# Will this change to a Trainium2 kernel pass its check?

The kernel runs 3 model parts in a row (persimmon, moonl, qwen317) on the 8 cores of one Trainium2 chip. It is written with Tile and Bass and kept as a source tree under src/, which a build step joins into one file. The check builds it, runs it in the instruction-level simulator with the race detector on, and compares the outputs with a reference. The source before the change passes.

## The change

~~~diff
--- a/src/common/exchange.py
+++ b/src/common/exchange.py
@@ -36,27 +36,35 @@
         for lo, hi, tile in chunks:
             last = ex.gather(tile[:], own[:, lo * n : hi * n])
     return chunks, last
-def to_rank0(ctx, stream, slot, mine, whole, behind=None, then=lambda: None):
+def to_rank0(ctx, stream, pieces, whole, behind=None, then=lambda: None):
     tc = ctx.tc
     with tc.collective(replica_groups=GROUP, shared_outs=[whole], sems=1, stream=stream) as cc:
         (got,) = cc.sems
         for arm in tc.SwitchCoreId([mybir.EngineType.Pool], n=128):
-            rank = arm.logical % CORES
+            rank, sent = arm.logical % CORES, []
             if rank:
                 peer = get_cc_xor_peer_info(arm.logical, rank)
-                send = cc.remote_dma(slot(rank), mine, remote_sem=got, pid=peer.peer_pid, routing_id=peer.peer_routing_id,
-                                     dma_engine_mask=peer.peer_dma_mask)
+                for slot, mine in pieces:
+                    sent.append(cc.remote_dma(slot(rank), mine, remote_sem=got, pid=peer.peer_pid, routing_id=peer.peer_routing_id,
+                                              dma_engine_mask=peer.peer_dma_mask))
             else:
                 total = sum(bin(get_cc_xor_peer_info(arm.logical + r, r).peer_dma_mask).count("1") for r in range(1, CORES))
                 cc.wait_entry_barrier(synchronizes=[whole])
-                send = ctx.nc.gpsimd.dma_start(out=slot(0), in_=mine)
-                cc.wait_inc(got, total, acquire=[whole])
+                for slot, mine in pieces:
+                    sent.append(ctx.nc.gpsimd.dma_start(out=slot(0), in_=mine))
+                cc.wait_inc(got, total * len(pieces), acquire=[whole])
                 then()
-            if behind is not None:
+            for send in sent if behind is not None else ():
                 order.after(ctx, send, behind, "others have the DMA engines")
-def publish(ctx, n, mine, tiles, behind):
-    whole = ctx.nc.dram_tensor(f"whole_{n}", [tiles, CORES, OWN, mine.shape[-1]], BF)
+def publish(ctx, name, n, y, blocks, behind=None):
+    count = sum(hi - lo for lo, hi in blocks)
+    whole, at, pieces, stores = ctx.nc.dram_tensor(f"whole_{name}", [count, CORES, OWN, y.shape[-1]], BF), 0, [], []
+    for lo, hi in blocks:
+        part = whole[at : at + hi - lo]
+        one = hi - lo == 1
+        pieces.append((lambda rank, part=part, one=one: part[0, rank] if one else part[:, rank], y[OWN * lo : OWN * hi, :]))
+        stores.append((ctx.outs[n][128 * lo : 128 * hi, :], part.rearrange("i r j f -> (i r j) f")))
+        at += hi - lo
     flat = whole[:, :, :, :].rearrange("i r j f -> (i r j) f")
-    to_rank0(ctx, f"publish_{n}", lambda rank: whole[:, rank, :, :], mine, flat, behind,
-             lambda: ctx.nc.gpsimd.dma_start(out=ctx.outs[n][:, :], in_=flat))
+    to_rank0(ctx, f"publish_{name}", pieces, flat, behind, lambda: [ctx.nc.gpsimd.dma_start(out=out, in_=in_) for out, in_ in stores])
 
--- a/src/common/places.py
+++ b/src/common/places.py
@@ -40,16 +40,16 @@
     "m_mixT": (2, A + 30), "m_one": (1 / 32, *(A + 55 + i / 32 for i in range(16))), "m_sq": (1, A + 38),
     "m_x3": (6, A + 32), "m_n3": (3, A + 39), "m_h3": (2, A + 42), "m_h3_all": (7.5, W + 88.5, W + 91, W + 96),
     "m_hid": (5, A + 44), "m_th": (1.25, A + 10, A + 11.25), "m_gate": (1.25, A + 12.5, A + 13.75),
-    "m_part": (3, A + 55, A + 58), "m_arrived": (3, A, A + 3, A + 6, A + 16, A + 19), "m_y1": (3, W + 116),
+    "m_part": (3, A + 55, A + 58, W + 103.5, W + 88.5), "m_arrived": (3, A, A + 3, A + 6, A + 16, A + 19), "m_y1": (3, W + 116),
 }
 QWEN = {
     "k_past": (4, A + 10, W + 106.5, W + 84, W + 110.5), "v_past": (16, W),
     "q_kT": (8, W + 16, A + 24), "q_w_qkv": (16, W + 60), "q_w_o": (8, W + 76),
     "q_sums": (1 / 32, A + 61), "q_sq": (1, A + 22.5), "q_n": (4, W + 119), "q_hT_own": (0.5, W + 123), "q_hT": (4, W + 24),
     "q_h": (4, W + 31), "q_part": (1, W + 35), "q_arrived": (8, W + 36), "q_y2": (1, W + 44), "q_one": (0.125, W + 45),
-    "q_qk": (1, W + 45.125), "q_u": (1, W + 46.125), "q_t": (1, W + 47.125), "q_sq2": (1, W + 48.125), "q_qkv": (0.75, W + 49.125),
-    "q_qm": (1, W + 50), "q_p": (1, W + 51), "q_pT": (1, W + 52), "q_dot": (0.5, W + 53), "q_fresh": (0.0625, W + 53.5),
-    "q_mix": (0.125, W + 53.625),
+    "q_qk": (1, W + 45.125), "q_u": (1, W + 46.125), "q_t": (1, W + 28), "q_sq2": (1, W + 29), "q_qkv": (0.75, W + 30),
+    "q_qm": (1, A + 10), "q_p": (1, A + 11), "q_pT": (1, A + 12), "q_dot": (0.5, A + 13), "q_fresh": (0.0625, A + 13.5),
+    "q_mix": (0.125, A + 13.625),
 }
 PLACES = CONST | PERSIMMON | MOONL | QWEN
 
--- a/src/moonl/down.py
+++ b/src/moonl/down.py
@@ -1,12 +1,17 @@
 from src.common.arena import Banks
 from src.common.exchange import Exchange
 from src.common.pipeline import Pipeline
-from src.common.types import ALU, BF, ENGINES, F32, OWN, P
+from src.common.types import ALU, BF, F32, OWN, P
 from src.moonl import config as c
-ORDER = (4, 0, 1, 2, 3)
-def tile(ctx, plan, i, pipe, ring):
-    nc, part, banks = ctx.nc, ctx.tile("m_part", [P, c.WIDTH], BF), [ring.next([P, 512], F32) for _ in range(c.WIDTH // 512)]
-    with pipe.section() as s:
+FIRST = c.TILES - 1
+def begin(ctx, plan):
+    plan.arrived = {i: ctx.tile("m_arrived", [P, c.WIDTH], BF) for i in range(c.TILES)}
+    plan.y, plan.parts = ctx.tile("m_y1", [c.MY_TOKENS, c.WIDTH], BF), {}
+    plan.pipe, plan.ring, plan.sums = Pipeline(ctx, "m_down"), Banks(ctx, "m_down", (0, 1, 2)), Banks(ctx, "m_sum", [6])
+def tile(ctx, plan, i):
+    nc, part = ctx.nc, ctx.tile("m_part", [P, c.WIDTH], BF)
+    banks = [plan.ring.next([P, 512], F32) for _ in range(c.WIDTH // 512)]
+    with plan.pipe.section() as s:
         for a, y in enumerate(banks):
             cols = slice(512 * a, 512 * a + 512)
             for k in range(c.HT):
@@ -17,35 +22,18 @@
             s.add(engine, nc.scalar.mul(part[:, cols], y[:], 0.5) if engine == "act" else nc.vector.tensor_scalar_mul(part[:, cols], y[:], 0.5))
         s.finish([plan.hid, plan.w_down], "full")
         s.finish([part, *banks], "act", "dve")
-    return part
-def collect(ctx, plan, tiles, ring, chunks=range(c.WIDTH // 512), done=None):
-    n = c.MY_TOKENS
-    lo, hi = OWN * min(tiles), OWN * (max(tiles) + 1)
-    for a in (512 * k for k in chunks):
-        y = ring.next([n, 512], F32)
+    plan.parts[i] = part
+def send(ctx, plan, stream, tiles):
+    with Exchange(ctx, [plan.arrived[i][:] for i in tiles], stream) as ex:
+        for i in tiles:
+            ex.scatter(plan.arrived[i][:], plan.parts[i][:], "R (S j) f -> S (R j) f", j=OWN)
+def collect(ctx, plan, tiles, done=lambda a: None):
+    n, lo, hi = c.MY_TOKENS, 32 * (OWN * min(tiles) // 32), OWN * (max(tiles) + 1)
+    for a in range(0, c.WIDTH, 512):
+        y = plan.sums.next([n, 512], F32)
         for t, i in enumerate(tiles):
             ctx.nc.tensor.matmul(y[:], ctx.const.pick_i[:, i, :n], plan.arrived[i][:, a : a + 512], start=t == 0,
                                  stop=t == len(tiles) - 1)
         ctx.nc.vector.tensor_tensor(plan.y[lo:hi, a : a + 512], y[lo:hi, :], plan.x3[lo:hi, a : a + 512], ALU.add)
-        if done:
-            done(a // 512)
-def run(ctx, plan, squares, normed, send):
-    plan.arrived = {i: ctx.tile("m_arrived", [P, c.WIDTH], BF) for i in ORDER}
-    plan.y = ctx.tile("m_y1", [c.MY_TOKENS, c.WIDTH], BF)
-    pipe, ring, sums = Pipeline(ctx, "m_down"), Banks(ctx, "m_down", range(6)), Banks(ctx, "m_sum", [6])
-    def scatter(ex, i, part):
-        ex.scatter(plan.arrived[i][:], part[:], "R (S j) f -> S (R j) f", j=OWN)
-    first, *rest = ORDER
-    with ctx.tc.manual_schedule(engines=ENGINES):
-        with Exchange(ctx, [plan.arrived[first][:]], "m_first") as ex:
-            scatter(ex, first, tile(ctx, plan, first, pipe, ring))
-        parts = [tile(ctx, plan, rest[0], pipe, ring)]
-        collect(ctx, plan, [first], sums, done=squares)
-        normed()
-        parts.append(tile(ctx, plan, rest[1], pipe, ring))
-        send()
-        with Exchange(ctx, [plan.arrived[i][:] for i in rest], "m_down") as ex:
-            for n, i in enumerate(rest):
-                scatter(ex, i, parts[n] if n < 2 else tile(ctx, plan, i, pipe, ring))
-    return [lambda k=k: collect(ctx, plan, rest, sums, (k,)) for k in range(c.WIDTH // 512)]
+        done(a // 512)
 
--- a/src/qwen317/out.py
+++ b/src/qwen317/out.py
@@ -17,7 +17,7 @@
                              start=False, stop=d == 1)
     part = ctx.tile("q_part", [P, 512], BF)
     nc.scalar.copy(part[:], ps[:])
-    exchange.to_rank0(ctx, "out", lambda r: plan.parts[:, r, :], part[:], plan.parts[:])
+    exchange.to_rank0(ctx, "out", [(lambda r: plan.parts[:, r, :], part[:])], plan.parts[:])
 def store(ctx, plan):
     nc = ctx.nc
     y = Banks(ctx, "q_y2", [0]).next([P, 512], F32)
--- a/src/schedule.py
+++ b/src/schedule.py
@@ -2,7 +2,6 @@
 from src.common.arena import Banks
 from src.common.types import ENGINES
 from src.moonl import attention as m_attention
-from src.moonl import config as m
 from src.moonl import down as m_down
 from src.moonl import latent
 from src.moonl import loads as m_loads
@@ -79,35 +78,42 @@
     ctx.stream.hold(plan.hg_arrived)
     q_loads.values(ctx, after)
     m_up.run(ctx, plan)
-    exchange.publish(ctx, 0, plan.y0[:], p.TILES, plan.hg_arrived)
+    exchange.publish(ctx, "0", 0, plan.y0, [(0, p.TILES)], plan.hg_arrived)
     ctx.stage()
+    return lambda: [q_loads.turn_keys(ctx, after, quarter, keys[quarter], Banks(ctx, "kT", [5, 7])) for quarter in (2, 3)]
+def moonl_ends_and_qwen(ctx, before, plan, turn_keys):
     ctx.const.log_and_exp(ctx)
-    def normed():
-        take.normed(ctx, after, plan.y)
-        for quarter in (2, 3):
-            q_loads.turn_keys(ctx, after, quarter, keys[quarter], Banks(ctx, "kT", [7]))
-    sums = m_down.run(ctx, plan, lambda a: take.squares(ctx, after, plan.y, a), normed, lambda: take.send(ctx, after))
-    ctx.stage()
-    return sums
-def qwen(ctx, before, plan, sums):
+    m_down.begin(ctx, before)
     with ctx.tc.manual_schedule(engines=ENGINES):
+        m_down.tile(ctx, before, m_down.FIRST)
+        m_down.send(ctx, before, "m_first", (m_down.FIRST,))
+        m_down.tile(ctx, before, 0)
+        m_down.collect(ctx, before, (m_down.FIRST,), lambda a: take.squares(ctx, plan, before.y, a))
+        take.normed(ctx, plan, before.y)
+        m_down.tile(ctx, before, 1)
+        take.send(ctx, plan)
+        m_down.send(ctx, before, "m_down", (0, 1))
+        turn_keys()
         out.begin(ctx, plan, before.y)
         take.copies(ctx, plan)
         ps = q_heads.project(ctx, plan)
-        sums[0]()
+        m_down.tile(ctx, before, 2)
         q_heads.norm_and_turn(ctx, plan, ps)
-        sums[1]()
         s = q_attention.scores(ctx, plan)
-        sums[2]()
+        m_down.tile(ctx, before, 3)
+        m_down.send(ctx, before, "m_down_2", (2, 3))
+        m_down.collect(ctx, before, (0, 1))
         q_attention.softmax(ctx, plan, s)
         q_attention.mix(ctx, plan)
         out.send(ctx, plan)
-        warm.pe(ctx, 14, plan.w_o[:, 0, :512])
+        warm.pe(ctx, 6, plan.w_o[:, 0, :512])
+        m_down.collect(ctx, before, (2, 3))
         out.store(ctx, plan)
-    exchange.publish(ctx, 1, before.y[:], m.TILES, plan.arrived)
+    exchange.publish(ctx, "1_a", 1, before.y, [(0, 2), (4, 5)])
+    exchange.publish(ctx, "1_b", 1, before.y, [(2, 4)])
 def run(ctx):
     first, second = Persimmon(), Moonl()
     finish, third = persimmon(ctx, first, second)
-    sums = moonl(ctx, second, third, finish)
-    qwen(ctx, second, third, sums)
+    turn_keys = moonl(ctx, second, third, finish)
+    moonl_ends_and_qwen(ctx, second, third, turn_keys)
 
~~~

## Review

The diff moves nine q_ entries of src/common/places.py and adds two places for m_part. From that hunk: what does the full table put at A + 10 to A + 14, at W + 24 to W + 31, and at W + 88.5 and W + 103.5?

~~~text
$ cat -n src/common/places.py | sed -n '1,60p'
1	SBUF_KB = 207.5
2	W, A = 16.5, 145.0
3	def _const(byte, size):
4	    return (size / 1024, byte / 1024)
5	CONST = {
6	    "ident": _const(0, 256), "mask": _const(256, 256), "ones": _const(512, 256), "pick": _const(768, 32),
7	    "vec": _const(800, 480), "eps": (32 / 1024, 1280 / 1024, 1312 / 1024), "own16": _const(1344, 32), "own": _const(1376, 192),
8	    "source": _const(9248, 64), "vec_rows": _const(1632, 256), "vec_raw": _const(1888, 256), "pick_i": _const(2848, 1152),
9	    "stats": (160 / 1024, *((2144 + 160 * i) / 1024 for i in range(4))),
10	    "rows": _const(4000, 4096),
11	    "x_own": _const(8096, 4096),
12	    "q_raw": _const(8096, 1024), "own_row": _const(9120, 64), "head": _const(9184, 32), "head_block": _const(9216, 32),
13	    "table": _const(12192, 3072), "swing": _const(15264, 1536),
14	    "m_turn_k": _const(12192, 512), "m_turn_q": _const(12704, 512), "m_cs": _const(13216, 256),
15	    "q_table": _const(13472, 2048), "of_batch": _const(15520, 1024),
16	}
17	PERSIMMON = {
18	    "w_qkv_in": (24, W + 24), "w_qkv": (24, W),
19	    "w_o": (16, *(W + 24 + 16 * a for a in range(4))),
20	    "w_up": (16, *(W + 88.5 + 16 * m for m in range(2))),
21	    "w_down": (8, W, W + 8, W + 16, W + 120.5),
22	    "h": (24, A), "b_qkv": (1.5, A + 59.5), "bias": (1.5, W + 124.5), "moments": (1 / 32, A + 56.5), "first_moments": (1 / 32, A + 56.625, A + 56.6875), "all_moments": (1 / 4, A + 56.75), "x_mine": (4, A + 47), "b_col": (1, A + 57),
23	    "x": (4, *(W + 88.5 + 4 * i for i in range(6))), "n1": (4, *(W + 112.5 + 4 * i for i in range(3))),
24	    "qT": (6, A + 24), "kT": (3, A + 30), "v": (3, A + 33), "sq": (2, A + 36), "qn": (2, A + 38, A + 40), "turned": (1, A + 42, A + 43),
25	    "tmp": (2, A + 44), "p": (1.5, A + 47, A + 48.5, A + 50), "pT": (1.5, A + 51.5, A + 53, A + 54.5),
26	    "one": (1 / 32, *(A + 56 + i / 32 for i in range(16))), "mix_out": (3, A + 56.5), "mix_in": (3, A + 59.5),
27	    "cs": (0.5, A + 46), "gains": (0.5, A + 46.5),
28	    "x1": (8, A + 24), "n2": (4, A + 32), "h2": (3, A + 36), "h2_all": (9, A, A + 3, A + 9, A + 15),
29	    "hid": (12, A + 39), "relu": (1.5, A + 51, A + 52.5, A + 54), "y0": (4, A + 51),
30	    "part": (6, A + 56, A + 32), "arrived": (6, *(A + 6 * a for a in range(4))),
31	}
32	MOONL = {
33	    "m_w_q": (54, W + 24), "m_w_kv": (10.5, W + 78),
34	    "m_w_lift": (18, W + 88.5), "m_w_kT": (9, W + 106.5),
35	    "m_w_o": (12, W, W + 12, A + 39),
36	    "m_w_gu": (24, W + 24), "m_w_down": (12, W + 48),
37	    "m_n1": (3, W + 115.5), "m_h": (2, W + 118.5), "m_lat_own": (1, W + 120.5), "m_lat": (5, A), "m_latT": (5, A + 5),
38	    "m_qT": (2, A + 10), "m_rot": (1.5, A + 12), "m_t1": (3, A + 13.5), "m_t2": (3, W + 121.5), "m_rotT": (1, W + 124.5),
39	    "m_qL": (5.75, A + 32), "m_p": (1.25, A + 56, A + 57.25, A + 58.5), "m_pT": (2, A + 18, A + 20), "m_mixL": (5.75, A + 24),
40	    "m_mixT": (2, A + 30), "m_one": (1 / 32, *(A + 55 + i / 32 for i in range(16))), "m_sq": (1, A + 38),
41	    "m_x3": (6, A + 32), "m_n3": (3, A + 39), "m_h3": (2, A + 42), "m_h3_all": (7.5, W + 88.5, W + 91, W + 96),
42	    "m_hid": (5, A + 44), "m_th": (1.25, A + 10, A + 11.25), "m_gate": (1.25, A + 12.5, A + 13.75),
43	    "m_part": (3, A + 55, A + 58), "m_arrived": (3, A, A + 3, A + 6, A + 16, A + 19), "m_y1": (3, W + 116),
44	}
45	QWEN = {
46	    "k_past": (4, A + 10, W + 106.5, W + 84, W + 110.5), "v_past": (16, W),
47	    "q_kT": (8, W + 16, A + 24), "q_w_qkv": (16, W + 60), "q_w_o": (8, W + 76),
48	    "q_sums": (1 / 32, A + 61), "q_sq": (1, A + 22.5), "q_n": (4, W + 119), "q_hT_own": (0.5, W + 123), "q_hT": (4, W + 24),
49	    "q_h": (4, W + 31), "q_part": (1, W + 35), "q_arrived": (8, W + 36), "q_y2": (1, W + 44), "q_one": (0.125, W + 45),
50	    "q_qk": (1, W + 45.125), "q_u": (1, W + 46.125), "q_t": (1, W + 47.125), "q_sq2": (1, W + 48.125), "q_qkv": (0.75, W + 49.125),
51	    "q_qm": (1, W + 50), "q_p": (1, W + 51), "q_pT": (1, W + 52), "q_dot": (0.5, W + 53), "q_fresh": (0.0625, W + 53.5),
52	    "q_mix": (0.125, W + 53.625),
53	}
54	PLACES = CONST | PERSIMMON | MOONL | QWEN
~~~

The table answers: q_qm to q_mix now lie at A + 10 to A + 13.75, inside k_past's place A + 10 to A + 14; q_t, q_sq2 and q_qkv lie between q_hT (ends W + 28) and q_h (W + 31); m_w_down holds W + 48 to W + 60; m_part's new places lie at W + 88.5, over m_h3_all's, and W + 103.5. From the diff's last hunk: what stands before the reordered calls in src/schedule.py?

~~~text
$ cat -n src/schedule.py | sed -n '1,80p'
1	from src.common import exchange, warm
2	from src.common.arena import Banks
3	from src.common.types import ENGINES
4	from src.moonl import attention as m_attention
5	from src.moonl import config as m
6	from src.moonl import down as m_down
7	from src.moonl import latent
8	from src.moonl import loads as m_loads
9	from src.moonl import oproj as m_oproj
10	from src.moonl import query
11	from src.moonl import up as m_up
12	from src.moonl.plan import Plan as Moonl
13	from src.persimmon import attention, down, heads, ln1, ln2, loads, oproj, up
14	from src.persimmon import config as p
15	from src.persimmon.plan import Plan as Persimmon
16	from src.qwen317 import attention as q_attention
17	from src.qwen317 import heads as q_heads
18	from src.qwen317 import loads as q_loads
19	from src.qwen317 import out, take
20	from src.qwen317.plan import Plan as Qwen
21	def persimmon(ctx, plan, after):
22	    loads.x(ctx, plan, (0,))
23	    loads.qkv(ctx, plan)
24	    loads.mine(ctx, plan)
25	    loads.x(ctx, plan, (1,))
26	    ctx.const.first(ctx)
27	    heads.load_tables(ctx, plan, slice(0, 1))
28	    loads.biases(ctx, plan)
29	    attention.run(ctx, plan, oproj.begin(ctx, plan))
30	    loads.up(ctx, plan)
31	    loads.down(ctx, plan)
32	    ctx.stage()
33	    ctx.const.blocks(ctx)
34	    oproj.run(ctx, plan)
35	    ln2.run(ctx, plan)
36	    ctx.stream.hold(plan.hg_arrived)
37	    m_loads.q(ctx, after)
38	    up.run(ctx, plan)
39	    m_loads.lift(ctx, after)
40	    ctx.stage()
41	    m_loads.tables(ctx, after)
42	    q_loads.masks(ctx, later := Qwen())
43	    q_loads.tables(ctx, later)
44	    finish = down.run(ctx, plan, lambda a: moonl_begins(ctx, plan, after, a), lambda a: load_ahead(ctx, plan, after, a))
45	    ctx.stage()
46	    return finish, later
47	def load_ahead(ctx, before, plan, a):
48	    if a:
49	        ctx.stream.hold(before.sent[a])
50	        m_loads.o(ctx, plan, a - 1)
51	    if a == 1:
52	        m_loads.turn_lift(ctx, plan)
53	def moonl_begins(ctx, before, plan, a):
54	    plan.y0 = before.y
55	    if a < latent.CHUNKS:
56	        latent.squares(ctx, plan, a)
57	    if a == latent.CHUNKS - 1:
58	        latent.norm(ctx, plan)
59	def moonl(ctx, plan, after, finish_before):
60	    latent.turn_own(ctx, plan)
61	    latent.project(ctx, plan)
62	    query.run(ctx, plan)
63	    finish_before()
64	    ctx.stream.hold(plan.lat_arrived)
65	    keys = [q_loads.keys(ctx, quarter) for quarter in range(4)]
66	    m_loads.mlp(ctx, plan)
67	    q_loads.weights(ctx, after)
68	    latent.turn_all(ctx, plan)
69	    m_attention.run(ctx, plan)
70	    m_attention.lift(ctx, plan)
71	    ctx.stage()
72	    m_oproj.run(ctx, plan)
73	    ctx.stage()
74	    ring = Banks(ctx, "kT", [2, 3])
75	    for quarter in (0, 1):
76	        q_loads.turn_keys(ctx, after, quarter, keys[quarter], ring)
77	    ctx.stage()
78	    q_loads.gain(ctx, after)
79	    ctx.stream.hold(plan.hg_arrived)
80	    q_loads.values(ctx, after)
~~~

From the diff's use of ctx.tile, Banks and the place table: does src/common/arena.py release an old tile when a new one takes its bytes or bank?

~~~text
$ cat -n src/common/arena.py | sed -n '1,80p'
1	from contextlib import ExitStack
2	from src.common.places import PLACES, SBUF_KB
3	KB = 1024
4	BANK = 2 * KB
5	SIZE = {"bfloat16": 2, "float32": 4}
6	class Arena:
7	    def __init__(self, tc):
8	        self.stack, self.count, self.turns = ExitStack(), 0, {}
9	        self.sb = self.stack.enter_context(tc.sbuf_pool(name="arena", bufs=1))
10	        self.ps = self.stack.enter_context(tc.psum_pool(name="banks", bufs=1))
11	    def _tag(self, name):
12	        self.count += 1
13	        return f"{name}_{self.count}"
14	    def tile(self, name, shape, dtype):
15	        size, *slots = PLACES[name]
16	        turn = self.turns[name] = self.turns.get(name, -1) + 1
17	        offset, need = int(slots[turn % len(slots)] * KB), SIZE[dtype.name]
18	        for n in shape[1:]:
19	            need *= n
20	        assert need <= size * KB and offset + need <= SBUF_KB * KB and offset % 32 == 0, (name, need, size, offset)
21	        return self.sb.tile(shape, dtype, name=name, tag=self._tag(name), offset=offset)
22	    def bank(self, name, shape, dtype, bank):
23	        return self.ps.tile(shape, dtype, name=name, tag=self._tag(name), offset=bank * BANK)
24	    def close(self):
25	        self.stack.close()
26	class Banks:
27	    def __init__(self, ctx, name, banks):
28	        self.mem, self.name, self.banks, self.turn = ctx.mem, name, list(banks), 0
29	    def next(self, shape, dtype):
30	        bank = self.banks[self.turn % len(self.banks)]
31	        self.turn += 1
32	        return self.mem.bank(self.name, shape, dtype, bank)
~~~

Arena shows each tile gets a fresh tag at a fixed offset and its turn cycles through the listed places; a replaced tile's release rests with Tile. The schedule shows quarters 0 and 1 turned before the diff's hunk. From the diff's softmax and mix calls: which banks, tiles and engines do the attention functions use, and what do they read?

~~~text
$ cat -n src/qwen317/attention.py | sed -n '1,75p'
1	from src.common import evac
2	from src.common.arena import Banks
3	from src.common.types import ACT, ALU, AX, BF, F32, P
4	from src.qwen317 import config as c
5	def scores(ctx, plan):
6	    nc, one = ctx.nc, plan.one
7	    ps = Banks(ctx, "q_qT", [5]).next([P, c.ROWS], BF)
8	    nc.tensor.transpose(ps[:], plan.qkv[:, 0, :], ctx.const.ident[:])
9	    qm = ctx.tile("q_qm", [P, c.BATCH, c.PAIR], BF)
10	    nc.vector.tensor_tensor(qm[:], ps[:, : c.PAIR].unsqueeze(1).broadcast_to([P, c.BATCH, c.PAIR]), plan.of_batch[:], ALU.mult)
11	    s = Banks(ctx, "q_s", [1]).next([c.ROWS, c.PAST], F32)
12	    for b in range(c.BATCH):
13	        g = b % c.GROUPS
14	        nc.tensor.matmul(s[32 * g : 32 * g + 32, :], qm[:, b, :], plan.kT[b // 8][:, b % 8, :], start=b < c.GROUPS,
15	                         stop=b >= c.BATCH - c.GROUPS)
16	    dot = ctx.tile("q_dot", [c.ROWS, c.HEAD], F32)
17	    nc.vector.tensor_tensor(dot[:], plan.qkv[:, 0, :], plan.qkv[:, 1, :], ALU.mult)
18	    nc.vector.reduce_sum(one[:, 12:13], dot[:], axis=AX.X)
19	    return s
20	def softmax(ctx, plan, s):
21	    nc, one = ctx.nc, plan.one
22	    plan.p, plan.fresh = ctx.tile("q_p", [c.ROWS, c.PAST], BF), ctx.tile("q_fresh", [c.ROWS, c.PAIR], BF)
23	    nc.vector.reduce_max(one[:, 13:14], s[:], axis=AX.X)
24	    nc.vector.tensor_scalar(one[:, 14:15], one[:, 13:14], one[:, 12:13], -1.0, ALU.max, ALU.mult)
25	    nc.scalar.activation(plan.p[:], s[:], ACT.Exp, bias=one[:, 14:15], scale=1.0, accum_out=one[:, 15:16])
26	    nc.scalar.activation(one[:, 16:17], one[:, 12:13], ACT.Exp, bias=one[:, 14:15], scale=1.0)
27	    nc.vector.tensor_tensor(one[:, 17:18], one[:, 15:16], one[:, 16:17], ALU.add)
28	    nc.vector.reciprocal(one[:, 18:19], one[:, 17:18])
29	    nc.vector.tensor_scalar_mul(plan.p[:], plan.p[:], one[:, 18:19])
30	    nc.vector.tensor_scalar(plan.fresh[:], plan.own_row[:], one[:, 16:17], one[:, 18:19], ALU.mult, ALU.mult)
31	def mix(ctx, plan):
32	    nc = ctx.nc
33	    ps, pT = Banks(ctx, "q_pT", [7]).next([P, c.ST, c.ROWS], BF), ctx.tile("q_pT", [P, c.ST, c.ROWS], BF)
34	    for k in range(c.ST):
35	        nc.tensor.transpose(ps[:, k, :], plan.p[:, 128 * k : 128 * k + 128], ctx.const.ident[:])
36	    evac.copy(ctx, pT[:], ps[:])
37	    out = Banks(ctx, "q_mix", [5]).next([P, 2, c.BATCH], F32)
38	    nc.tensor.matmul(out[:].rearrange("p d b -> p (d b)"), plan.qkv[:, 2, :], plan.fresh[:], start=True, stop=False)
39	    by_head = pT[:].rearrange("p k (g d b) -> p k g d b", g=c.GROUPS, d=2)
40	    for b in range(c.BATCH):
41	        for k in range(c.ST):
42	            nc.tensor.matmul(out[:, :, b], plan.v_past[:, b, k, :], by_head[:, k, b % c.GROUPS, :, b], start=False,
43	                             stop=b == c.BATCH - 1 and k == c.ST - 1)
44	    plan.mix = ctx.tile("q_mix", [P, 3 * c.BATCH], BF)
45	    nc.gpsimd.memset(plan.mix[:, c.PAIR :], 0.0)
46	    evac.copy(ctx, plan.mix[:, : c.PAIR], out[:].rearrange("p d b -> p (d b)"))
~~~

From the diff's ring constructions on banks 0, 1, 2 and 6, and 5 and 7 for kT: which banks does each other user name in src/?

~~~text
$ grep -rnE 'Banks\(|\.bank\(|PSUM|warm\.pe|def pe' src
src/qwen317/attention.py:7:    ps = Banks(ctx, "q_qT", [5]).next([P, c.ROWS], BF)
src/qwen317/attention.py:11:    s = Banks(ctx, "q_s", [1]).next([c.ROWS, c.PAST], F32)
src/qwen317/attention.py:33:    ps, pT = Banks(ctx, "q_pT", [7]).next([P, c.ST, c.ROWS], BF), ctx.tile("q_pT", [P, c.ST, c.ROWS], BF)
src/qwen317/attention.py:37:    out = Banks(ctx, "q_mix", [5]).next([P, 2, c.BATCH], F32)
src/qwen317/take.py:21:    spread, ps = plan.n[OWN, :].rearrange("t (p k) -> t k p", k=c.KT), Banks(ctx, "q_hT", [7]).next([P, c.KT, c.BATCH], BF)
src/qwen317/heads.py:6:    ps = Banks(ctx, "q_qkv", [4]).next([c.ROWS, 4, c.HEAD], F32)
src/qwen317/out.py:7:    plan.part_ps, plan.parts = Banks(ctx, "q_o", [3]).next([P, 512], F32), ctx.tile("q_arrived", [P, CORES, 512], BF)
src/qwen317/out.py:23:    y = Banks(ctx, "q_y2", [0]).next([P, 512], F32)
src/moonl/latent.py:22:    turn.with_gain(ctx, Banks(ctx, "m_turn", [6, 7]), plan.n1, lambda k: plan.h[:, k, :], "moonl_g_a")
src/moonl/latent.py:25:    ps = Banks(ctx, "m_kv", [0]).next([n, c.LAT + c.ROT], F32)
src/moonl/latent.py:39:    plan.latT, ring = ctx.tile("m_latT", [P, c.LT + 1, c.TOKENS], BF), Banks(ctx, "m_latT", [6, 7])
src/moonl/down.py:35:    pipe, ring, sums = Pipeline(ctx, "m_down"), Banks(ctx, "m_down", range(6)), Banks(ctx, "m_sum", [6])
src/moonl/query.py:7:    plan.qT, ring = ctx.tile("m_qT", [P, c.HEADS, n], BF), Banks(ctx, "m_q", [4, 5])
src/moonl/query.py:16:    rot, ring = ctx.tile("m_rot", [n, c.HEADS, c.ROT], BF), Banks(ctx, "m_rot", [1, 2])
src/moonl/query.py:26:    ps = Banks(ctx, "m_rotT", [3]).next([P, c.PAIRS, n], BF)
src/moonl/query.py:32:    plan.qL, ring = ctx.tile("m_qL", [P, c.LT, c.TILES, 2, c.PAIRS, 16], BF), Banks(ctx, "m_qL", [0, 1, 2, 4, 5])
src/moonl/up.py:9:    ring = Banks(ctx, "m_gu", range(2, 2 + RING))
src/moonl/attention.py:33:    one_bank, two_banks = Banks(ctx, "m_s", [0, 1, 2, 3]), Banks(ctx, "m_s2", [0, 2])
src/moonl/attention.py:34:    ps_t, ps_m, waiting, pTs = Banks(ctx, "m_pT", [4, 5]), Banks(ctx, "m_mix", [6, 7]), [], {}
src/moonl/attention.py:65:    plan.mixT, ring = ctx.tile("m_mixT", [P, c.HEADS, n], BF), Banks(ctx, "m_lift", [0, 2])
src/moonl/loads.py:41:    plan.w_kT, ring = ctx.tile("m_w_kT", [P, c.HEADS, c.LAT], BF), Banks(ctx, "m_kT", [7, 6])
src/moonl/oproj.py:10:    ring = Banks(ctx, "m_x3", [4, 5, 6])
src/moonl/oproj.py:36:    turn.with_gain(ctx, Banks(ctx, "m_turn3", [0, 1]), rows, lambda k: own[:, k * n : k * n + n], "moonl_g_m", step=2)
src/schedule.py:21:def persimmon(ctx, plan, after):
src/schedule.py:74:    ring = Banks(ctx, "kT", [2, 3])
src/schedule.py:88:            q_loads.turn_keys(ctx, after, quarter, keys[quarter], Banks(ctx, "kT", [7]))
src/schedule.py:105:        warm.pe(ctx, 14, plan.w_o[:, 0, :512])
src/common/warm.py:4:def pe(ctx, count, values):
src/common/warm.py:5:    ps = Banks(ctx, "warm", [BANK]).next([P, 512], F32)
src/common/arena.py:32:        return self.mem.bank(self.name, shape, dtype, bank)
src/common/consts.py:60:        turned = ctx.mem.bank("vecT", [P, count], BF, 7)
src/persimmon/down.py:30:    pipe, ring, sums = Pipeline(ctx, "down"), Banks(ctx, "down", range(6)), Banks(ctx, "sum", [6])
src/persimmon/ln2.py:26:    warm.pe(ctx, 8, values)
src/persimmon/ln2.py:28:    own, ring = ctx.tile("h2", [P, c.KT * n], BF), Banks(ctx, "turn2", [6, 7])
src/persimmon/ln2.py:30:    warm.pe(ctx, 7, values)
src/persimmon/up.py:10:    ring = Banks(ctx, "up", range(RING))
src/persimmon/attention.py:33:    ps_qk, ps_v, ps_t, ps_m = (Banks(ctx, name, [bank]) for name, bank in (("qk", 0), ("v", 1), ("turn", 6), ("mix", 7)))
src/persimmon/attention.py:34:    one_bank, two_banks, ps_ln = Banks(ctx, "s", [2, 3, 4]), Banks(ctx, "s2", [2, 4]), Banks(ctx, "ln1", [5])
src/persimmon/attention.py:35:    early, waiting, turned_p, turned, normed = Banks(ctx, "ln1", [2, 3, 4, 5]), [], [], {}, {}
src/persimmon/attention.py:53:        warm.pe(ctx, 20, plan.xs[0][:, :512])
(43 lines in all)
~~~

The same reordering puts take.normed, take.send and take.copies among the m_down tiles. From those names in the diff: which tiles, banks, engines and stream does src/qwen317/take.py use?

~~~text
$ cat -n src/qwen317/take.py | sed -n '1,70p'
1	from src.common import exchange, norms
2	from src.common.arena import Banks
3	from src.common.types import ACT, ALU, BF, CORES, F32, P
4	from src.qwen317 import config as c
5	OWN = slice(64, 80)
6	def squares(ctx, plan, y1, a):
7	    if a == 0:
8	        plan.sums = ctx.tile("q_sums", [P, 8], F32)
9	    sq = ctx.tile("q_sq", [P, 512], BF)
10	    ctx.nc.scalar.activation(sq[OWN, :], y1[OWN, 512 * a : 512 * a + 512], ACT.Square, accum_out=plan.sums[OWN, a : a + 1])
11	def normed(ctx, plan, y1):
12	    nc, s = ctx.nc, plan.sums
13	    nc.vector.scalar_tensor_tensor(s[OWN, 3:4], s[OWN, 0:1], 2.0, s[OWN, 1:2], ALU.mult, ALU.add)
14	    nc.vector.tensor_tensor(s[OWN, 4:5], s[OWN, 3:4], s[OWN, 2:3], ALU.add)
15	    norms.inverse_root(ctx, s[OWN, 5:6], s[OWN, 4:5], c.EPS, 1.0 / c.WIDTH, OWN)
16	    n = plan.n = ctx.tile("q_n", [P, c.WIDTH], BF)
17	    nc.vector.tensor_scalar_mul(n[OWN, : c.BEFORE], y1[OWN, :], s[OWN, 5:6])
18	    nc.vector.tensor_copy(n[OWN, c.BEFORE :], n[OWN, : c.WIDTH - c.BEFORE])
19	def send(ctx, plan):
20	    nc = ctx.nc
21	    spread, ps = plan.n[OWN, :].rearrange("t (p k) -> t k p", k=c.KT), Banks(ctx, "q_hT", [7]).next([P, c.KT, c.BATCH], BF)
22	    for k in range(c.KT):
23	        nc.tensor.transpose(ps[:, k, :], spread[:, k, :], ctx.const.ident[OWN, OWN])
24	    own, plan.hT = ctx.tile("q_hT_own", [P, c.KT * c.BATCH], BF), ctx.tile("q_hT", [P, CORES, c.KT * c.BATCH], BF)
25	    nc.vector.tensor_copy(own[:], ps[:].rearrange("p k b -> p (k b)"))
26	    plan.arrived = exchange.gather(ctx, "take", plan.hT[:], own[:])
27	def copies(ctx, plan):
28	    plan.h = ctx.tile("q_h", [P, c.KT, c.ROWS], BF)
29	    got = plan.hT[:, c.SOURCE, :].rearrange("p (k b) -> p k b", b=c.BATCH)
30	    for lo, engine in ((0, ctx.nc.vector.tensor_copy), (8, ctx.nc.scalar.copy)):
31	        out = plan.h[:, lo : lo + 8, :].rearrange("p k (r b) -> p k r b", b=c.BATCH)
32	        engine(out, got[:, lo : lo + 8, :].unsqueeze(2).broadcast_to([P, 8, c.ROWS // c.BATCH, c.BATCH]))
~~~

The lines show s taken on bank 1 in scores (line 11) and read in softmax (lines 23 and 25), while the diff puts m_down.tile for tile 3, ring banks 0, 1, 2, between the two. take.send uses bank 7 (line 21). From arena.py's offset argument: how do the docs treat a tile allocated over one that is read later?

~~~text
$ grep -rnE 'overlap|released|release.*(last|implicit|auto)|deadlock|offset=' docs
(library or docs, not printed)
~~~

Bank 1 remains the doubt raised by the diff and attention.py lines 11 and 23. From arena.py's pool tile calls with an offset: where in lib/ is the overlap or the release of a tile placed at a given offset decided?

~~~text
$ grep -rnE 'overlap|def release|use.after|deadlock|offset: int' lib/concourse
(library or docs, not printed)
~~~

The docs grep pointed to docs/trainium-docs/programming-models/02-tile.md lines 48 to 65, which say that tiles with offsets may overlap and that Tile adds waits at the first write. The lib grep did not show where that is decided. From there: what becomes of a read of the older tile, such as s in bank 1, issued after the newer tile's first write?

~~~text
$ cat -n docs/trainium-docs/programming-models/02-tile.md | sed -n '36,74p'
(library or docs, not printed)
~~~

From the diff's use of c.WIDTH // 512 in down.py: how does src/moonl/down.py build and finish each tile before the change, and on which engines?

~~~text
$ cat -n src/moonl/down.py | sed -n '1,51p'
1	from src.common.arena import Banks
2	from src.common.exchange import Exchange
3	from src.common.pipeline import Pipeline
4	from src.common.types import ALU, BF, ENGINES, F32, OWN, P
5	from src.moonl import config as c
6	ORDER = (4, 0, 1, 2, 3)
7	def tile(ctx, plan, i, pipe, ring):
8	    nc, part, banks = ctx.nc, ctx.tile("m_part", [P, c.WIDTH], BF), [ring.next([P, 512], F32) for _ in range(c.WIDTH // 512)]
9	    with pipe.section() as s:
10	        for a, y in enumerate(banks):
11	            cols = slice(512 * a, 512 * a + 512)
12	            for k in range(c.HT):
13	                last = nc.tensor.matmul(y[:], plan.hid[:, k, i].rearrange("p r j -> p (r j)"), plan.w_down[:, k, cols],
14	                                        start=k == 0, stop=k == c.HT - 1)
15	            engine = ("act", "dve")[(a + i) % 2]
16	            s.wait(engine, "full", s.add("full", last))
17	            s.add(engine, nc.scalar.mul(part[:, cols], y[:], 0.5) if engine == "act" else nc.vector.tensor_scalar_mul(part[:, cols], y[:], 0.5))
18	        s.finish([plan.hid, plan.w_down], "full")
19	        s.finish([part, *banks], "act", "dve")
20	    return part
21	def collect(ctx, plan, tiles, ring, chunks=range(c.WIDTH // 512), done=None):
22	    n = c.MY_TOKENS
23	    lo, hi = OWN * min(tiles), OWN * (max(tiles) + 1)
24	    for a in (512 * k for k in chunks):
25	        y = ring.next([n, 512], F32)
26	        for t, i in enumerate(tiles):
27	            ctx.nc.tensor.matmul(y[:], ctx.const.pick_i[:, i, :n], plan.arrived[i][:, a : a + 512], start=t == 0,
28	                                 stop=t == len(tiles) - 1)
29	        ctx.nc.vector.tensor_tensor(plan.y[lo:hi, a : a + 512], y[lo:hi, :], plan.x3[lo:hi, a : a + 512], ALU.add)
30	        if done:
31	            done(a // 512)
32	def run(ctx, plan, squares, normed, send):
33	    plan.arrived = {i: ctx.tile("m_arrived", [P, c.WIDTH], BF) for i in ORDER}
34	    plan.y = ctx.tile("m_y1", [c.MY_TOKENS, c.WIDTH], BF)
35	    pipe, ring, sums = Pipeline(ctx, "m_down"), Banks(ctx, "m_down", range(6)), Banks(ctx, "m_sum", [6])
36	    def scatter(ex, i, part):
37	        ex.scatter(plan.arrived[i][:], part[:], "R (S j) f -> S (R j) f", j=OWN)
38	    first, *rest = ORDER
39	    with ctx.tc.manual_schedule(engines=ENGINES):
40	        with Exchange(ctx, [plan.arrived[first][:]], "m_first") as ex:
41	            scatter(ex, first, tile(ctx, plan, first, pipe, ring))
42	        parts = [tile(ctx, plan, rest[0], pipe, ring)]
43	        collect(ctx, plan, [first], sums, done=squares)
44	        normed()
45	        parts.append(tile(ctx, plan, rest[1], pipe, ring))
46	        send()
47	        with Exchange(ctx, [plan.arrived[i][:] for i in rest], "m_down") as ex:
48	            for n, i in enumerate(rest):
49	                scatter(ex, i, parts[n] if n < 2 else tile(ctx, plan, i, pipe, ring))
50	    return [lambda k=k: collect(ctx, plan, rest, sums, (k,)) for k in range(c.WIDTH // 512)]
~~~

The count of banks per m_down tile rests on c.WIDTH in the diff, and the size of s on c.PAST and c.ROWS in attention.py line 11. What values do the config files give c.WIDTH and c.PAST?

~~~text
$ grep -rnE '^ *(WIDTH|TILES|MY_TOKENS|PAST|ROWS|BANK|HT|ST|BATCH|OWN|EARLY|[A-Z, ]*WIDTH[A-Z, ]*|[A-Z, ]*PAST[A-Z, ]*)\b.*=' src
src/qwen317/config.py:1:BATCH, WIDTH, HEAD, PAST, HEADS_A_KEY = 16, 2048, 128, 512, 2
src/qwen317/config.py:6:ST = PAST // 128
src/qwen317/config.py:9:ROWS = GROUPS * PAIR
src/qwen317/take.py:5:OWN = slice(64, 80)
src/moonl/config.py:2:TOKENS, WIDTH, HEADS, NOPE, ROT, LAT, HIDDEN = 640, 1536, 12, 128, 64, 384, 4096
src/moonl/config.py:6:TILES = TOKENS // 128
src/moonl/config.py:10:MY_TOKENS = TILES * OWN
src/moonl/config.py:11:ROWS = PAIRS * OWN
src/moonl/config.py:13:HT = MY_HIDDEN // 128
src/common/warm.py:3:BANK = 7
src/common/arena.py:4:BANK = 2 * KB
src/common/types.py:11:OWN = P // CORES
src/persimmon/config.py:2:TOKENS, WIDTH, HEADS, HEAD, HIDDEN = 768, 2048, 32, 64, 8192
src/persimmon/config.py:6:TILES = TOKENS // 128
src/persimmon/config.py:11:MY_TOKENS = TILES * OWN
src/persimmon/config.py:13:HT = MY_HIDDEN // 128
~~~

02-tile.md line 48 says of tiles placed with offset= that the first write of one is held back until each tile that was written before it on the same bytes has been used for the last time. WIDTH is 1536, so each m_down tile takes 3 banks; PAST is 512, so s fills 2048 bytes, one bank. From line 9 of down.py: does src/common/pipeline.py keep Tile's wait at a section's first write of a bank, or does the section drop it?

~~~text
$ cat -n src/common/pipeline.py | sed -n '1,70p'
1	ENGINE = {"act": "scalar", "dve": "vector"}
2	class Pipeline:
3	    def __init__(self, ctx, name, counters=("full", "act", "dve")):
4	        self.ctx, self.name, self.sections = ctx, name, 0
5	        self.sem = {c: ctx.tc.alloc_semaphore(f"{name}_{c}") for c in counters}
6	    def section(self):
7	        self.sections += 1
8	        return Section(self)
9	class Section:
10	    def __init__(self, pipe):
11	        self.nc, self.sem, self.done = pipe.ctx.nc, pipe.sem, {}
12	        self.count = dict.fromkeys(pipe.sem, 0)
13	        self.guard = pipe.ctx.tc.tile_critical(name=f"{pipe.name}_{pipe.sections}", done=self.done)
14	    def __enter__(self):
15	        self.guard.__enter__()
16	        return self
17	    def __exit__(self, *error):
18	        return self.guard.__exit__(*error)
19	    def add(self, counter, instruction):
20	        instruction.then_inc(self.sem[counter], 1)
21	        self.count[counter] += 1
22	        return self.count[counter]
23	    def wait(self, engine, counter, count):
24	        if count > 0:
25	            getattr(self.nc, ENGINE.get(engine, engine)).wait_ge(self.sem[counter], count)
26	    def finish(self, tiles, *counters):
27	        for c in counters:
28	            if self.count[c]:
29	                self.done.setdefault((self.sem[c], self.count[c]), []).extend(tiles)
~~~

The last lines show each section is a tile_critical; they do not show how Tile waits at its entry, so that detail stays unread. Whether the wait stands at entry or at the bank 1 matmul, it needs softmax's reads of s, which are programmed behind the section. The question for the run: does the build stop on this cycle?

## Verdict

1. The change moves m_down.tile for tile 3 between scores and softmax, and narrows the ring from banks 0 to 5 to banks 0, 1, 2. WIDTH 1536 / 512 = 3 banks, so each tile takes 0, 1, 2.
2. attention.py line 11 puts s on bank 1 (PAST 512 x 4 bytes = 2048). Lines 23 (vector) and 25 (scalar) read it in softmax.
3. Before, sums[2]() on bank 6 stood between scores and softmax, so nothing claimed bank 1 while s was live.
4. Now tile 3 claims bank 1. By 02-tile.md line 48 its first write waits for the last use of s. manual_schedule covers ENGINES; likely it keeps program order. Tile 3's copies (down.py lines 15 to 17, i = 3: vector for a = 0 and 2, scalar for a = 1) stand ahead of softmax's reads on the same engines and need tile 3's matmuls. Those matmuls wait for softmax: a cycle. This weighs most.
5. Places: q_t, q_sq2 and q_qkv fit W + 28 to W + 30.75, between q_hT and q_h. q_qm to q_mix overlie k_past at A + 10; quarters 0 and 1 are turned at schedule.py lines 75 and 76. m_part at W + 88.5 overlies m_h3_all; its last reader was not read, so this is open.
6. collect's rows are 0 to 32, 32 to 64 and 64 to 80, disjoint. The Pipeline and to_rank0 semaphore counts, and Tile's wait at section entry, remain open and weigh less.

Forecast: deadlock.

## The check

~~~text
tile_stack_persimmon_moonl_qwen317.py: 44 modules, 1574 lines
E   concourse.bass_interp.DeadlockException: Deadlock detected!
E   Tile m_down_4193 (needed by I-5440, InstRemoteWaitInc from src/common/pipeline.py:15) is waiting for a slot of tag 'm_down_554' of pool 'banks' (bufs=1); live tiles on the bytes of that tag's free slots: q_s_4171.
E   If tiles on the same bytes must be live at the same time, give one of them other bytes, for example with offset= or a larger ring window.
Core 0 deadlocked waiting for tile slot m_down_4193 (space=PSUM, bytes=262144, tag=Some("m_down_554_banks_98")) in I-5440
(cores stuck: [0]; every core's waits and its program are in check.log)
1 failed
~~~

## Finding the cause

The run names q_s as the live tile that holds the bank m_down needs, as the verdict gave. Of the banks the earlier grep listed, 4 has only q_qkv (src/qwen317/heads.py line 6) in the qwen part. Is q_qkv's last use before scores takes its bank?

~~~text
$ cat -n src/qwen317/heads.py | sed -n '1,50p'
1	from src.common import norms
2	from src.common.arena import Banks
3	from src.common.types import ACT, ALU, BF, F32
4	from src.qwen317 import config as c
5	def project(ctx, plan):
6	    ps = Banks(ctx, "q_qkv", [4]).next([c.ROWS, 4, c.HEAD], F32)
7	    for k in range(c.KT):
8	        ctx.nc.tensor.matmul(ps[:], plan.h[:, k, :], plan.w_qkv[:, k, :], start=k == 0, stop=k == c.KT - 1)
9	    return ps
10	def norm_and_turn(ctx, plan, ps):
11	    nc = ctx.nc
12	    one = plan.one = ctx.tile("q_one", [c.ROWS, 32], F32)
13	    qk, u, t, sq = (ctx.tile(name, [c.ROWS, 2, c.HEAD], F32) for name in ("q_qk", "q_u", "q_t", "q_sq2"))
14	    plan.qkv = ctx.tile("q_qkv", [c.ROWS, 3, c.HEAD], BF)
15	    nc.vector.tensor_scalar_mul(u[:, 0, :], ps[:, 1, :], plan.head[:, 1:2])
16	    nc.vector.scalar_tensor_tensor(qk[:, 0, :], ps[:, 0, :], plan.head[:, 0:1], u[:, 0, :], ALU.mult, ALU.add)
17	    nc.scalar.copy(qk[:, 1, :], ps[:, 2, :])
18	    for n in range(2):
19	        nc.scalar.activation(sq[:, n, :], qk[:, n, :], ACT.Square, accum_out=one[:, n : n + 1])
20	    norms.inverse_root(ctx, one[:, 2:4], one[:, 0:2], c.EPS, 1.0 / c.HEAD)
21	    nc.scalar.copy(plan.qkv[:, 2, :], ps[:, 3, :])
22	    nc.vector.tensor_tensor(u[:], qk[:], plan.table[:, :, 0, :], ALU.mult)
23	    for lo, other in ((0, 64), (64, 0)):
24	        nc.vector.tensor_tensor(t[:, :, lo : lo + 64], qk[:, :, other : other + 64], plan.table[:, :, 1, lo : lo + 64], ALU.mult)
25	    nc.vector.tensor_tensor(u[:], u[:], t[:], ALU.add)
26	    for n in range(2):
27	        nc.vector.tensor_scalar_mul(plan.qkv[:, n, :], u[:, n, :], one[:, 2 + n : 3 + n])
~~~

The deadlock lies between scores and softmax. From src/schedule.py of the changed kernel: do the calls after norm_and_turn name any function that takes ps, and which other calls stand between scores and softmax?

~~~text
$ cat -n src/schedule.py | sed -n '82,119p'
82	    ctx.stage()
83	    return lambda: [q_loads.turn_keys(ctx, after, quarter, keys[quarter], Banks(ctx, "kT", [5, 7])) for quarter in (2, 3)]
84	def moonl_ends_and_qwen(ctx, before, plan, turn_keys):
85	    ctx.const.log_and_exp(ctx)
86	    m_down.begin(ctx, before)
87	    with ctx.tc.manual_schedule(engines=ENGINES):
88	        m_down.tile(ctx, before, m_down.FIRST)
89	        m_down.send(ctx, before, "m_first", (m_down.FIRST,))
90	        m_down.tile(ctx, before, 0)
91	        m_down.collect(ctx, before, (m_down.FIRST,), lambda a: take.squares(ctx, plan, before.y, a))
92	        take.normed(ctx, plan, before.y)
93	        m_down.tile(ctx, before, 1)
94	        take.send(ctx, plan)
95	        m_down.send(ctx, before, "m_down", (0, 1))
96	        turn_keys()
97	        out.begin(ctx, plan, before.y)
98	        take.copies(ctx, plan)
99	        ps = q_heads.project(ctx, plan)
100	        m_down.tile(ctx, before, 2)
101	        q_heads.norm_and_turn(ctx, plan, ps)
102	        s = q_attention.scores(ctx, plan)
103	        m_down.tile(ctx, before, 3)
104	        m_down.send(ctx, before, "m_down_2", (2, 3))
105	        m_down.collect(ctx, before, (0, 1))
106	        q_attention.softmax(ctx, plan, s)
107	        q_attention.mix(ctx, plan)
108	        out.send(ctx, plan)
109	        warm.pe(ctx, 6, plan.w_o[:, 0, :512])
110	        m_down.collect(ctx, before, (2, 3))
111	        out.store(ctx, plan)
112	    exchange.publish(ctx, "1_a", 1, before.y, [(0, 2), (4, 5)])
113	    exchange.publish(ctx, "1_b", 1, before.y, [(2, 4)])
114	def run(ctx):
115	    first, second = Persimmon(), Moonl()
116	    finish, third = persimmon(ctx, first, second)
117	    turn_keys = moonl(ctx, second, third, finish)
118	    moonl_ends_and_qwen(ctx, second, third, turn_keys)
~~~

The grep listed bank 3 for q_o and bank 0 for q_y2 in src/qwen317/out.py. Do these banks meet a q_s on bank 4?

~~~text
$ cat -n src/qwen317/out.py | sed -n '1,40p'
1	from src.common import exchange
2	from src.common.arena import Banks
3	from src.common.types import BF, CORES, F32, P
4	from src.qwen317 import config as c
5	from src.qwen317.take import OWN
6	def begin(ctx, plan, y1):
7	    plan.part_ps, plan.parts = Banks(ctx, "q_o", [3]).next([P, 512], F32), ctx.tile("q_arrived", [P, CORES, 512], BF)
8	    ctx.nc.gpsimd.memset(plan.parts[:], 0.0)
9	    for a in range(4):
10	        lo = 512 * a % c.BEFORE
11	        ctx.nc.tensor.matmul(plan.part_ps[32 * a : 32 * a + 32, :], plan.source[OWN, :], y1[OWN, lo : lo + 512], start=True, stop=False)
12	def send(ctx, plan):
13	    nc, ps = ctx.nc, plan.part_ps
14	    for d in range(2):
15	        for a in range(4):
16	            nc.tensor.matmul(ps[32 * a : 32 * a + 32, :], plan.mix[:, 16 * d : 16 * d + 32], plan.w_o[:, d, 512 * a : 512 * a + 512],
17	                             start=False, stop=d == 1)
18	    part = ctx.tile("q_part", [P, 512], BF)
19	    nc.scalar.copy(part[:], ps[:])
20	    exchange.to_rank0(ctx, "out", [(lambda r: plan.parts[:, r, :], part[:])], plan.parts[:])
21	def store(ctx, plan):
22	    nc = ctx.nc
23	    y = Banks(ctx, "q_y2", [0]).next([P, 512], F32)
24	    for r in range(CORES):
25	        nc.tensor.matmul(y[:], ctx.const.ident[:], plan.parts[:, r, :], start=r == 0, stop=r == CORES - 1)
26	    y2 = ctx.tile("q_y2", [P, 512], BF)
27	    nc.vector.tensor_copy(y2[:], y[:])
28	    for a in range(4):
29	        (nc.sync, nc.scalar)[a % 2].dma_start(out=ctx.outs[2][:, 512 * a : 512 * a + 512], in_=y2[32 * a : 32 * a + 16, :])
~~~

Project and norm_and_turn hold the uses of q_qkv's ps; its last read, heads.py line 21, precedes scores. Softmax alone takes s after tile 3, per schedule.py lines 102 to 107. Banks 3 and 0 in out.py do not meet bank 4. Does moving q_s to bank 4 let the build order the kernel?

The message names m_down_4193, held from its slot by the live tile q_s_4171 in the pool banks. attention.py line 11 places q_s on bank 1. schedule.py line 102 writes it in scores and line 106 reads it in softmax. The change puts m_down.tile(ctx, before, 3) at line 103, between them, with its ring on banks 0, 1, 2. WIDTH 1536 / 512 gives 3 banks, so tile 3 needs bank 1. Its first write there must wait for softmax's last read of q_s, yet manual_schedule keeps those reads behind the section, so neither side can go first. Before the change, sums[2]() on bank 6 stood there. Bank 4 holds q_qkv, whose last read in norm_and_turn (heads.py line 21) comes before scores.

~~~diff
--- a/src/qwen317/attention.py
+++ b/src/qwen317/attention.py
@@ -8,7 +8,7 @@
     nc.tensor.transpose(ps[:], plan.qkv[:, 0, :], ctx.const.ident[:])
     qm = ctx.tile("q_qm", [P, c.BATCH, c.PAIR], BF)
     nc.vector.tensor_tensor(qm[:], ps[:, : c.PAIR].unsqueeze(1).broadcast_to([P, c.BATCH, c.PAIR]), plan.of_batch[:], ALU.mult)
-    s = Banks(ctx, "q_s", [1]).next([c.ROWS, c.PAST], F32)
+    s = Banks(ctx, "q_s", [4]).next([c.ROWS, c.PAST], F32)
     for b in range(c.BATCH):
         g = b % c.GROUPS
         nc.tensor.matmul(s[32 * g : 32 * g + 32, :], qm[:, b, :], plan.kT[b // 8][:, b % 8, :], start=b < c.GROUPS,
~~~

The build likely orders the m_down section for tile 3 on banks 0 to 2 while q_s stays live on bank 4, and the check likely passes. The semaphore counts of the two publishes and the new m_part places were not traced to the end, so a second fault there remains possible.

~~~text
tile_stack_persimmon_moonl_qwen317.py: 44 modules, 1574 lines
Relative error of output 0 in the simulator: 3.826e-03
Relative error of output 1 in the simulator: 5.262e-03
Relative error of output 2 in the simulator: 5.652e-03
1 passed
~~~

## Why

In src/schedule.py the change puts m_down.tile for tile 3 between q_attention.scores, which writes q_s, and q_attention.softmax, which reads it. The m_down ring in src/moonl/down.py now covers banks 0, 1 and 2, and each tile takes three, so tile 3 needs bank 1, where src/qwen317/attention.py placed q_s. Tile's scheduler stopped at the build: m_down_4193 waited for a slot on whose bytes q_s_4171 was live, and the reads of q_s stood behind tile 3 in the program. With q_s moved to bank 4 and nothing else altered, the check passed. In the source before the change and in the version that passed, no m_down tile took q_s's bank between scores and softmax; in the version that failed, one did.

Read before the verdict: src/common/places.py:1-60, src/schedule.py:1-80, src/common/arena.py:1-80, src/qwen317/attention.py:1-75, src/qwen317/take.py:1-70, docs/trainium-docs/programming-models/02-tile.md:36-74, src/moonl/down.py:1-51, src/common/pipeline.py:1-70.
